# Will this change to a Trainium2 kernel pass its check?

The kernel runs 3 model parts in a row (loftr, wavlm, wan) on the 8 cores of one Trainium2 chip. It is written with Tile and Bass and kept as a source tree under src/, which a build step joins into one file. The check builds it, runs it in the instruction-level simulator with the race detector on, and compares the outputs with a reference. The source before the change passes.

## The change

~~~diff
--- a/src/loftr/attention.py
+++ b/src/loftr/attention.py
@@ -1,5 +1,6 @@
 from src.common.exchange import SWAP_COLUMNS
 from src.common.types import ACT, ALU, BF16, PART
+from src.common.warm import NS
 from src.loftr.config import FLOOR, TILES
 from src.loftr.qkv import GROUPS, Qkv, biases
 HEADS = ((0, slice(0, 64)), (1, slice(64, 128)))
@@ -116,6 +117,7 @@
     q.values(2)
     a.divide(0)
     a.values(1)
+    k.warm.fill(2 * NS)
     a.scores(2)
     a.roots(1)
     a.states(2)
--- a/src/loftr/config.py
+++ b/src/loftr/config.py
@@ -12,6 +12,6 @@
 )
 OWN_VECTORS = (("loftr_b_q", 1, 128, own_heads), ("loftr_b_k", 1, 128, own_heads))
 ROW_BIASES = ("b_o", "b_mdown", "b_mup")
-N_ROWS = 4
+N_ROWS = 128
 SHARDS = {}
 
--- a/src/loftr/load.py
+++ b/src/loftr/load.py
@@ -13,6 +13,7 @@
         k.nc.sync.dma_start(out=tile[:], in_=k.ins["loftr_x"][PART * i : PART * i + PART, :])
 def rows(k, batch):
     k.live["loftr.x"] = x = k.sbuf("loftr.x")
+    k.nc.gpsimd.memset(x[:], 0.0)
     for i in range(TILES):
         batch.add(x, x[CHUNK * i : CHUNK * i + CHUNK, :], k.ins["loftr_x"][own_tokens(k.pids[batch.queue], i), :])
 def small(k, batch):
--- a/src/loftr/mlp.py
+++ b/src/loftr/mlp.py
@@ -5,6 +5,7 @@
 from src.common.pipe import copy
 from src.common.transpose import columns_with_gain, rows_to_columns
 from src.common.types import ACT, ALU, BF16
+from src.common.warm import NS
 from src.loftr.config import EPS, N_ROWS, ROW_BIASES, TILES, TOKENS
 CHUNKS = (slice(0, 384), slice(384, 768))
 def row_index(name):
@@ -15,9 +16,10 @@
     t["loftr.x2_ps"] = banks = [k.psum([TOKENS, 384]) for _ in CHUNKS]
     for ps, at in zip(banks, CHUNKS):
         pick, row = row_bias(k, rows, N_ROWS, row_index("b_o"), at.start, at.stop, TOKENS)
-        started = accumulate(nc, ps[:], [(pick, row), (k.consts.ident[0:TOKENS, 0:TOKENS], x[:, at])], stop=False)
+        started = accumulate(nc, ps[:], [(pick, row), (k.consts.ident[:, 0:TOKENS], x[:, at])], stop=False)
     k.mark("loftr.mix + 1 us", started)
     start_up(k)
+    k.warm.fill(5 * NS)
     raw = k.small("ln80_raw", [TOKENS, 2, nc.vector.BN_STATS_DIM])
     for n, (ps, at) in enumerate(zip(banks, CHUNKS)):
         accumulate(nc, ps[:], [(mix[:, i, :], w[:, i, at]) for i in range(6)], start=False)
--- a/src/loftr/plan.py
+++ b/src/loftr/plan.py
@@ -12,7 +12,7 @@
     Buf("loftr.b_v", (128,), BF16, "start", "loftr.attn"),
     Buf("loftr.causal", (128,), BF16, "start", "loftr.attn"),
     Buf("loftr.x_all", (D,), BF16, "start", "loftr.attn", bufs=TILES),
-    Buf("loftr.x", (D,), BF16, "start", "loftr.out", rows=TOKENS),
+    Buf("loftr.x", (D,), BF16, "start", "loftr.out"),
     Buf("loftr.junk", (D,), BF16, "loftr.qkv", "loftr.qkv"),
     Buf("loftr.hT", (6, TILES * PART), BF16, "loftr.qkv", "loftr.attn"),
     Buf("loftr.e", (256,), F32, "loftr.qkv", "loftr.attn", bufs=4),
--- a/src/schedule.py
+++ b/src/schedule.py
@@ -31,7 +31,7 @@
         batch("tables", "sync", other_tables, wavlm_load.positions), fill(1),
     ),
     "loftr.up": (tables(GELU), mlp.up),
-    "loftr.down": (mlp.down, tables(LOGS), mlp.rows, turn_vectors, wavlm_load.gains, rope.tables),
+    "loftr.down": (mlp.down, tables(LOGS), mlp.rows, turn_vectors, wavlm_load.gains, rope.tables, fill(0.43)),
     "wavlm.qkv": (
         load("wavlm.w_o", "wavlm.w_up", "wavlm.w_down", "wan.w_mod/a", "wan.w_ck"), wavlm_qkv.qkv,
     ),
@@ -47,7 +47,7 @@
     ),
     "wavlm.mlp": (wavlm_mlp.mlp, close, opened("wan.x"), tables(LOGS)),
     "wan.mod": (
-        memory.values, load("wan.w_mod:1/b", "wan.w_v", "wan.w_up|0", "wan.w_up|2"), memory.key_roots, memory.scale_keys,
+        memory.values, load("wan.w_mod:1/b", "wan.w_v", "wan.w_up|0", "wan.w_up|2"), memory.key_roots, memory.scale_keys, fill(0.65),
     ),
     "wan.memory": (),
     "wavlm.reduce": (step(wavlm_mlp.reduce, fold.gain_and_bias),),
@@ -70,16 +70,16 @@
     "wan.rope": (rope.query_scale,),
     "wan.attn": (wan_attention.attend,),
     "wan.gates": (
-        arrived("wan.cv_hbm", "wan.ck_hbm"), load("wan.w_cq|1", "wan.w_cq|3"), memory.fetch, close,
-        load("wan.w_co|0", "wan.w_co|2", "wan.w_co|1", "wan.w_co|3", "wan.w_up|3"),
-        opened("wan.h2"), mod.gate2, step(mod.gain, 4), fill(1),
+        arrived("wan.mod/b", "wan.cv_hbm", "wan.ck_hbm"), mod.gate2, load("wan.w_cq|1", "wan.w_cq|3"), memory.fetch, close,
+        load("wan.w_co|0", "wan.w_co|2", "wan.w_co|1", "wan.w_co|3", "wan.w_up|3", "wan.w_down"),
+        opened("wan.h2"), step(mod.gain, 4), fill(1),
     ),
     "wan.out": (wan_out.out_projection,),
     "wan.queries": (cross.queries,),
     "wan.cross": (cross.cross,),
     "wan.crossout": (wan_out.cross_out,),
     "wan.gather": (
-        wan_out.gather_rows, close, fetched("wan.h2b"), load("wan.w_down"),
+        wan_out.gather_rows, close, fetched("wan.h2b"),
         opened("wan.parts"), mlp.send_output, enter.send_output, tables(GELU),
         mod.gate5, wan_mlp.bias_rows, fill(2.2),
     ),
--- a/src/wan/load.py
+++ b/src/wan/load.py
@@ -7,8 +7,8 @@
     Load("wan.w_mod:1/b", share=(768, 3072), gate="wavlm.parts + 3 us"), Load("wan.w_v", own=256), Load("wan.w_up|0"), Load("wan.w_up|2"),
     Load("wan.w_o|0", gate="wan.xT"), Load("wan.w_o|1", piece=768),
     Load("wan.w_o|2", gate="wan.stat_q_all"), Load("wan.w_o|3"), Load("wan.w_cq|0"), Load("wan.w_cq|2", piece=768), Load("wan.w_up|1"),
-    Load("wan.w_cq|1", gate="wan.mix_all"), Load("wan.w_cq|3"), *(Load(f"wan.w_co|{q}") for q in (0, 2, 1, 3)),
-    Load("wan.w_up|3"), Load("wan.w_down", rows=HTILE),
+    Load("wan.w_cq|1", gate="wan.mix + 1 us"), Load("wan.w_cq|3"), *(Load(f"wan.w_co|{q}") for q in (0, 2, 1, 3)),
+    Load("wan.w_up|3"), Load("wan.w_down", rows=HTILE, piece=384),
 ]
 def small(k, batch):
     nc, ins, t = k.nc, k.ins, k.live
--- a/src/wan/mod.py
+++ b/src/wan/mod.py
@@ -44,7 +44,9 @@
                 for part in (high, low):
                     lhs = part[:, f : f + 1].to_broadcast([128, TOKENS])
                     k.nc.tensor.matmul(ps[p, n, :], lhs, k.consts.ident, start=part is high, stop=part is low)
-        k.nc.vector.tensor_copy(gate[:, 384 * c : 384 * c + 384], ps[:].rearrange("p n c -> p (n c)"))
+        one = k.nc.vector.tensor_copy(gate[:, 384 * c : 384 * c + 384], ps[:].rearrange("p n c -> p (n c)"))
+        if c == 0:
+            k.mark("wan.mix + 1 us", one)
 def gate5(k):
     high, low = _two_parts(k, 5)
     k.live["wan.gate5"] = gate = k.sbuf("wan.gate5")
--- a/src/wan/plan.py
+++ b/src/wan/plan.py
@@ -16,7 +16,7 @@
     *quarters("cq", D, *[("wan.qk", "wan.queries"), ("wan.gates", "wan.queries")] * 2),
     *quarters("co", D, *[("wan.gates", "wan.crossout")] * 4),
     *quarters("up", HIDDEN, *[(first, "wan.up") for first in ("wan.mod", "wan.qk", "wan.mod", "wan.gates")]),
-    Buf("wan.w_down", (HTILES, D), BF16, "wan.gather", "wan.down"),
+    Buf("wan.w_down", (HTILES, D), BF16, "wan.gates", "wan.down"),
 ]
 EARLY = [
     Buf("wan.rows", (D,), BF16, "start", "wan.reduce"),
--- a/src/wavlm/attention.py
+++ b/src/wavlm/attention.py
@@ -28,6 +28,7 @@
         for head in range(2):
             for key in range(2):
                 k.nc.tensor.transpose(turned[:, head, key, :], p[:, head, key * 128 : (key + 1) * 128], k.consts.ident)
+        k.warm.fill(2 * NS if u == 3 else 0)
     def copy(self, u):
         b, i = divmod(u, 2)
         if i == 0:
--- a/src/wavlm/load.py
+++ b/src/wavlm/load.py
@@ -3,6 +3,7 @@
 from src.common.halves import HALVES
 from src.common.linear import row_pick
 from src.common.stream import Load
+from src.common.types import PART
 from src.wavlm.config import HALF, ROW_BIASES, ROW_GAINS, TOKENS
 LOADS = [Load(f"wavlm.w_{name}", own=128) for name in "qkv"] + [Load("wavlm.w_o", gate="loftr.y"), Load("wavlm.w_up"), Load("wavlm.w_down")]
 def small(k, batch):
@@ -13,6 +14,7 @@
         batch.add(rows, rows[i : i + 1, :], ins["wavlm_" + name].rearrange("(o c) -> o c", o=1))
     batch.add(rows, rows[2:3, 0:128], ins["wavlm_b_v"].rearrange("(o c) -> o c", o=1)[:, own_heads(k.pids[batch.queue], 128)])
     t["wavlm.gain_rows"] = gains = k.sbuf("wavlm.gain_rows")
+    nc.gpsimd.memset(gains[:], 0.0)
     for i, name in enumerate(ROW_GAINS):
         batch.add(gains, gains[i : i + 1, :], ins["wavlm_" + name].rearrange("(o c) -> o c", o=1))
     t["wavlm.kp"] = kp = k.sbuf("wavlm.kp")
@@ -23,7 +25,7 @@
         ps = k.psum([128, HALF])
         for h, p in HALVES:
             row = k.live["wavlm.gain_rows"][:, HALF * h : HALF * (h + 1)]
-            k.nc.tensor.matmul(ps[p, :], row_pick(k, len(ROW_GAINS), i, TOKENS), row, start=True, stop=True)
+            k.nc.tensor.matmul(ps[p, :], row_pick(k, PART, i, TOKENS), row, start=True, stop=True)
         k.nc.scalar.copy(gains[:, i, :], ps[:])
 def positions(k, batch):
     k.live["wavlm.pos"] = pos = k.sbuf("wavlm.pos")
--- a/src/wavlm/plan.py
+++ b/src/wavlm/plan.py
@@ -9,7 +9,7 @@
     Buf("wavlm.w_up", (6, HIDDEN), BF16, "wavlm.qkv", "wavlm.mlp"),
     Buf("wavlm.w_down", (3, D), BF16, "wavlm.qkv", "wavlm.mlp"),
     Buf("wavlm.rows", (D,), BF16, "start", "wavlm.reduce"),
-    Buf("wavlm.gain_rows", (D,), BF16, "start", "loftr.down", rows=4),
+    Buf("wavlm.gain_rows", (D,), BF16, "start", "loftr.down"),
     Buf("wavlm.gains", (4, HALF), BF16, "loftr.down", "wavlm.end"),
     Buf("wavlm.pos", (2, 2, 256), BF16, "start", "wavlm.attn"),
     Buf("wavlm.hT", (8, 6 * TOKENS), BF16, "loftr.qkv", "wavlm.qkv"),
~~~

## Review

Nothing of the schedule has been read yet. The change moves gate2 and the load of wan.w_down and adds two fills in src/schedule.py. What is the full order of stages and steps there?

~~~text
$ cat -n src/schedule.py | sed -n '1,80p'
1	from concourse import mybir
2	from src.common import consts, halves, vectors, warm
3	from src.common.kernel import Kernel
4	from src.common.stages import STAGES
5	from src.common.steps import arrived, batch, close, fetched, fill, ident, load, make_pairs, opened, other_tables, step, tables, turn_vectors, vectors_of
6	from src.loftr import attention, load as loftr_load, mlp, plan as loftr_plan
7	from src.wan import attention as wan_attention, cross, enter, fold, load as wan_load, memory, mlp as wan_mlp, mod
8	from src.wan import out as wan_out, plan as wan_plan, qkv as wan_qkv, rope
9	from src.wavlm import attention as wavlm_attention, load as wavlm_load, mlp as wavlm_mlp, out as wavlm_out
10	from src.wavlm import plan as wavlm_plan, qkv as wavlm_qkv
11	PLAN = [*consts.BUFS, *halves.BUFS, *warm.BUFS, *vectors.BUFS, *loftr_plan.BUFS, *wavlm_plan.BUFS, *wan_plan.BUFS]
12	LOADS = [*loftr_load.LOADS, *wavlm_load.LOADS, *wan_load.LOADS]
13	EXCHANGES = {**loftr_plan.EXCHANGES, **wavlm_plan.EXCHANGES, **wan_plan.EXCHANGES}
14	SHARED = {**loftr_plan.SHARED, **wavlm_plan.SHARED, **wan_plan.SHARED}
15	ORDERED = {getattr(mybir.EngineType, e) for e in ("SP", "PE", "DVE", "Activation", "Pool")}
16	LOGS, GELU = "natural_log_exp_and_others", "gelu_apprx_tanh_and_others"
17	WORK = {
18	    "start": (
19	        loftr_load.tokens, tables(LOGS), batch("first", "scalar", ident, vectors_of("first"), loftr_load.small),
20	        load("loftr.w_k"), batch("own", "sync", vectors_of("own"), loftr_load.own), load("loftr.w_q", "loftr.w_v", "loftr.w_o"),
21	        batch("rows", "gpsimd", loftr_load.rows), load("loftr.w_mup:0", "loftr.w_mup:1"),
22	        batch("later", "sync", vectors_of("later"), wavlm_load.small, wan_load.small, wan_load.angles),
23	        opened("loftr.mix"), fill(4),
24	    ),
25	    "loftr.qkv": (attention.heads,),
26	    "loftr.attn": (
27	        attention.attend, opened("loftr.y"),
28	    ),
29	    "loftr.out": (
30	        mlp.out_projection, load("loftr.w_mdown:0", "loftr.w_mdown:1", "wavlm.w_q", "wavlm.w_k", "wavlm.w_v"),
31	        batch("tables", "sync", other_tables, wavlm_load.positions), fill(1),
32	    ),
33	    "loftr.up": (tables(GELU), mlp.up),
34	    "loftr.down": (mlp.down, tables(LOGS), mlp.rows, turn_vectors, wavlm_load.gains, rope.tables),
35	    "wavlm.qkv": (
36	        load("wavlm.w_o", "wavlm.w_up", "wavlm.w_down", "wan.w_mod/a", "wan.w_ck"), wavlm_qkv.qkv,
37	    ),
38	    "wavlm.attn": (
39	        wavlm_attention.attend, batch("memory", "sync", wan_load.memory, gate="wavlm.mix_all"), load("wan.w_k"),
40	        opened("wavlm.h2"), wavlm_mlp.fold, fill(0.65),
41	    ),
42	    "wavlm.out": (wavlm_out.out_projection,),
43	    "wavlm.gather": (
44	        wavlm_out.gather_rows, arrived("wavlm.h2T"),
45	        tables(GELU), mod.silu, memory.columns, wavlm_out.residual_rows, load("wan.w_mod:0/b", "wan.w_cv", "wan.w_q"),
46	        memory.keys, step(mod.modulation, "a"), step(mod.send, "a"), memory.key_sums, step(rope.send_stats, "cstat"), make_pairs,
47	    ),
48	    "wavlm.mlp": (wavlm_mlp.mlp, close, opened("wan.x"), tables(LOGS)),
49	    "wan.mod": (
50	        memory.values, load("wan.w_mod:1/b", "wan.w_v", "wan.w_up|0", "wan.w_up|2"), memory.key_roots, memory.scale_keys,
51	    ),
52	    "wan.memory": (),
53	    "wavlm.reduce": (step(wavlm_mlp.reduce, fold.gain_and_bias),),
54	    "wavlm.end": (),
55	    "wan.x": (enter.enter,),
56	    "wan.values": (
57	        step(fold.weights, "k"), step(fold.weights, "q"), load("wan.w_o|0", "wan.w_o|1"), fold.column_biases, step(mod.modulation, "b"),
58	        step(fold.weights, "v"), fold.row_bias,
59	    ),
60	    "wan.qk": (
61	        wan_qkv.rows_copy, step(wan_qkv.project, "k", 0), step(wan_qkv.project, "k", 1), step(wan_qkv.stats, "k"), step(rope.turn, "k", 0),
62	        step(rope.send_stats, "stat_k"), step(memory.send, "cv"), step(memory.send, "ck"), step(mod.send, "b"),
63	        step(wan_qkv.project, "q", 0), step(rope.turn, "k", 1), step(wan_qkv.project, "q", 1), step(wan_qkv.stats, "q"), step(rope.turn, "q", 0),
64	        step(rope.send_stats, "stat_q"), arrived("wan.stat_k_all", "wan.stat_q_all"),
65	        load("wan.w_o|2", "wan.w_o|3", "wan.w_cq|0", "wan.w_cq|2", "wan.w_up|1"), enter.residual,
66	    ),
67	    "wan.v": (
68	        step(rope.turn, "q", 1), rope.key_scale, step(wan_qkv.values, (0, 1, 2)), step(rope.scale_key, 0), step(rope.scale_key, 1),
69	    ),
70	    "wan.rope": (rope.query_scale,),
71	    "wan.attn": (wan_attention.attend,),
72	    "wan.gates": (
73	        arrived("wan.cv_hbm", "wan.ck_hbm"), load("wan.w_cq|1", "wan.w_cq|3"), memory.fetch, close,
74	        load("wan.w_co|0", "wan.w_co|2", "wan.w_co|1", "wan.w_co|3", "wan.w_up|3"),
75	        opened("wan.h2"), mod.gate2, step(mod.gain, 4), fill(1),
76	    ),
77	    "wan.out": (wan_out.out_projection,),
78	    "wan.queries": (cross.queries,),
79	    "wan.cross": (cross.cross,),
80	    "wan.crossout": (wan_out.cross_out,),
~~~

The schedule's first 80 lines were shown: wan.gates opens with arrived, then the load of wan.w_cq|1 at line 73, and gate2 at line 75. The gate of the load of wan.w_cq|1 is set in src/wan/load.py and resolved elsewhere. How does src/common/stream.py choose queues, gates and pieces?

~~~text
$ cat -n src/common/stream.py | sed -n '1,58p'
1	import re
2	from dataclasses import dataclass
3	from src.common.order import after
4	from src.common.own import own_heads, own_share
5	from src.common.types import PART
6	RING = 8
7	PIECE = 1536
8	@dataclass(frozen=True)
9	class Load:
10	    buf: str
11	    own: int = 0
12	    share: tuple = ()
13	    rows: int = PART
14	    gate: str = ""
15	    piece: int = PIECE
16	class Batch:
17	    def __init__(self, k, queue, name):
18	        self.k, self.queue, self.name, self.items, self.tiles = k, queue, name, [], []
19	    def add(self, tile, out, src):
20	        self.items.append((out, src))
21	        if not any(tile is t for t in self.tiles):
22	            self.tiles.append(tile)
23	    def issue(self, gate=""):
24	        k = self.k
25	        sem = k.tc.alloc_semaphore("batch_" + self.name)
26	        with k.tc.tile_critical(name="batch_" + self.name, done={(sem, 16 * len(self.items)): self.tiles}) as section:
27	            for out, src in self.items:
28	                self.queue.dma_start(out=out, in_=src).then_inc(sem, 16)
29	        if gate:
30	            after(k.tc, section, k.exchange.sent[gate], "the exchange has the DMA engines to itself")
31	class Stream:
32	    def __init__(self, k, loads):
33	        self.k, self.loads, self.count = k, {load.buf: load for load in loads}, 0
34	        self.ring = [k.tc.alloc_semaphore(f"stream{i}") for i in range(RING)]
35	    def issue(self, *names):
36	        for name in names:
37	            self._issue(self.loads.pop(name))
38	    def _issue(self, load):
39	        k = self.k
40	        sem, self.count = self.ring[self.count % RING], self.count + 1
41	        k.live[load.buf] = tile = k.sbuf(load.buf)
42	        name, kind, part = re.fullmatch(r"([^/:|]+)([:|]?)(\d?)(?:/.*)?", load.buf).groups()
43	        src = k.ins[name.replace(".", "_")].rearrange("(k p) n -> p k n", p=load.rows)
44	        if load.share:
45	            src = src[:, :, own_share(k.pid, *load.share)]
46	        if load.own:
47	            src = src[:, :, own_heads(k.pid, load.own)]
48	        if kind:
49	            n = src.shape[1] // {":": 2, "|": 4}[kind]
50	            src = src[:, n * int(part) : n * (int(part) + 1), :]
51	        n = -(-src.shape[2] // load.piece)
52	        width = src.shape[2] // n
53	        with k.tc.tile_critical(name="load_" + re.sub(r"\W", "_", load.buf), done={(sem, 16 * n): [tile]}) as section:
54	            for lo in range(0, n * width, width):
55	                at = slice(lo, lo + width)
56	                k.nc.sync.dma_start(out=tile[0 : load.rows, :, at], in_=src[:, :, at]).then_inc(sem, 16)
57	        if load.gate:
58	            after(k.tc, section, k.exchange.sent[load.gate], "the exchange has the DMA engines to itself")
~~~

The change alters the row counts given to row_pick, which src/common/linear.py may define. What slices does it take?

~~~text
$ cat -n src/common/linear.py | sed -n '1,9p'
1	def accumulate(nc, out, pairs, start=True, stop=True):
2	    last = len(pairs) - 1
3	    for i, (lhsT, rhs) in enumerate(pairs):
4	        one = nc.tensor.matmul(out, lhsT, rhs, start=start and i == 0, stop=stop and i == last)
5	    return one
6	def row_pick(k, n_rows, row, tokens):
7	    return k.consts.ident[0:n_rows, row : row + 1].to_broadcast([n_rows, tokens])
8	def row_bias(k, rows_tile, n_rows, row, lo, hi, tokens):
9	    return row_pick(k, n_rows, row, tokens), rows_tile[0:n_rows, lo:hi]
~~~

The change alters mod.gate2 and its place in the stage. What do src/wan/mod.py lines 1 to 57 read and write?

~~~text
$ cat -n src/wan/mod.py | sed -n '1,57p'
1	from src.common.exchange import SLOTS
2	from src.common.halves import HALVES
3	from src.common.pipe import copy
4	from src.common.types import ACT, ALU, BF16, F32
5	from src.wan.config import TILES, TOKENS
6	PARTS = {"a": (3, "wan_b_mod"), "b": (6, "wan_b_mod+")}
7	def silu(k):
8	    nc, cond = k.nc, k.vectors["wan_cond"]
9	    half, k.live["wan.silu"] = k.small("wan_half", [128, TILES]), k.sbuf("wan.silu")
10	    nc.scalar.activation(half[:], cond, ACT.Tanh, scale=0.5)
11	    nc.vector.tensor_scalar(half[:], half[:], 1.0, 0.5, op0=ALU.add, op1=ALU.mult)
12	    nc.vector.tensor_tensor(k.live["wan.silu"][:], half[:], cond, ALU.mult)
13	def modulation(k, part):
14	    nc, t, (tiles, bias) = k.nc, k.live, PARTS[part]
15	    w = [t["wan.w_mod/a"]] if part == "a" else [t[f"wan.w_mod:{n}/b"] for n in range(2)]
16	    x, ps, n = t["wan.silu"], k.psum([128, tiles]), TILES // len(w)
17	    for m in range(tiles):
18	        for i in range(TILES):
19	            nc.tensor.matmul(ps[:, m : m + 1], w[i // n][:, i % n, m * 128 : (m + 1) * 128], x[:, i : i + 1], start=i == 0, stop=i == TILES - 1)
20	    t["wan.mod_own/" + part] = own = k.sbuf("wan.mod_own/" + part)
21	    nc.vector.tensor_tensor(own[:], ps[:], k.vectors[bias], ALU.add)
22	def send(k, part):
23	    all_cores = k.live["wan.mod/" + part][:].rearrange("p (r m) -> p r m", r=8)
24	    k.exchange.send("wan.mod/" + part, SLOTS, k.live["wan.mod_own/" + part][:], all_cores)
25	def vector(k, i):
26	    part, at = ("a", i) if i < 2 else ("b", i - 2)
27	    return k.live["wan.mod/" + part][:, TILES * at : TILES * at + TILES]
28	def gain(k, i):
29	    k.live[f"wan.gain{i}"] = gain = k.scratch.tile([128, TILES], F32, name=f"wan_gain{i}", tag=f"wan_gain{i}", bufs=1)
30	    k.nc.vector.tensor_scalar_add(gain[:], vector(k, i), 1.0)
31	def _two_parts(k, i):
32	    high, low = k.small("wan_high", [128, TILES], BF16), k.small("wan_low", [128, TILES], BF16)
33	    k.nc.vector.tensor_copy(high[:], vector(k, i))
34	    k.nc.vector.tensor_tensor(low[:], vector(k, i), high[:], ALU.subtract)
35	    return high, low
36	def gate2(k):
37	    high, low = _two_parts(k, 2)
38	    k.live["wan.gate2"] = gate = k.sbuf("wan.gate2")
39	    for c in range(2):
40	        ps = k.psum([128, 3, 128])
41	        for n in range(3):
42	            for h, p in HALVES:
43	                f = 6 * h + 3 * c + n
44	                for part in (high, low):
45	                    lhs = part[:, f : f + 1].to_broadcast([128, TOKENS])
46	                    k.nc.tensor.matmul(ps[p, n, :], lhs, k.consts.ident, start=part is high, stop=part is low)
47	        k.nc.vector.tensor_copy(gate[:, 384 * c : 384 * c + 384], ps[:].rearrange("p n c -> p (n c)"))
48	def gate5(k):
49	    high, low = _two_parts(k, 5)
50	    k.live["wan.gate5"] = gate = k.sbuf("wan.gate5")
51	    for c in range(4):
52	        ps = k.psum([128, 3, 128])
53	        for n in range(3):
54	            for part in (high, low):
55	                lhs = part[:, 3 * c + n : 3 * c + n + 1].to_broadcast([128, 128])
56	                k.nc.tensor.matmul(ps[:, n, :], lhs, k.consts.ident, start=part is high, stop=part is low)
57	        copy(k.nc.scalar if c % 2 else k.nc.vector, gate[:, 384 * c : 384 * c + 384], ps[:].rearrange("p n c -> p (n c)"))
~~~

Those files show row_pick takes ident rows 0 to n_rows. Open hazards: unwritten rows at N_ROWS 128, memset against batch loads, the new gate's wait cycle, and the arrived order. How does src/common/exchange.py wait?

~~~text
$ cat -n src/common/exchange.py | sed -n '1,52p'
1	from src.common.types import BF16, CORES
2	GROUP = [list(range(CORES))]
3	class Exchange:
4	    def __init__(self, k, buffers, shared):
5	        self.k, self.buffers, self.shared = k, buffers, shared
6	        self.arrived = {}
7	        self.sent = {}
8	        self.open_name = None
9	    def open(self, name, stream=None):
10	        k = self.k
11	        for b in self.buffers[name]:
12	            k.live[b] = self._in_hbm(b) if b in self.shared else k.sbuf(b)
13	        outs = [self._all(b) for b in self.buffers[name]]
14	        self.open_name, self.block = name, k.tc.collective(replica_groups=GROUP, shared_outs=outs, sems=len(outs), stream=stream)
15	        self.cc = self.block.__enter__()
16	        self.incs = {b: (sem, 0) for b, sem in zip(self.buffers[name], self.cc.sems)}
17	    def _in_hbm(self, name):
18	        return self.k.nc.dram_tensor(name.replace(".", "_"), list(self.shared[name]), BF16, addr_space="Shared")
19	    def _all(self, name):
20	        return self.k.live[name][:, :] if name in self.shared else self.k.live[name][:]
21	    def send(self, buf, form, src, dst=None, **more):
22	        name = self.buffers[self.open_name][buf] if isinstance(buf, int) else buf
23	        dst, (sem, inc) = self.k.live[name][:] if dst is None else dst, self.incs[name]
24	        self.incs[name] = sem, inc + self.cc.remote_dma_broadcast_einops(dst, src, remote_sem=sem, **form, **more)
25	        self.sent[self.open_name] = self.sent[name] = self.cc.last_trigger
26	    def wait(self, *names):
27	        for name in names:
28	            wait = self.cc.wait_inc(*self.incs.pop(name), acquire=[self._all(name)])
29	            self.arrived.setdefault(self.open_name, wait)
30	            self.arrived[name] = wait
31	    def close(self):
32	        self.wait(*self.incs)
33	        self.block.__exit__(None, None, None)
34	        self.open_name = None
35	SLOTS = dict(repeat="R p c -> S p R c")
36	ROWS = dict(repeat="R (j t) c -> S (R j) t c")
37	TILE_MAJOR_ROWS = dict(repeat="R (t j) c -> S (R j) t c")
38	SWAP_COLUMNS = dict(rearrange="R p S c -> S p R c")
39	SWAP_ROWS = dict(rearrange="R (S j) c -> S (R j) c")
40	SWAP_TILE_ROWS = dict(rearrange="R (S j) t c -> S (R j) t c")
41	def gather(k, name, src):
42	    k.exchange.send(name + "_hbm", SLOTS, src, k.live[name + "_hbm"][:, :].rearrange("p (r c) -> p r c", r=CORES))
43	def fetch(k, name):
44	    k.live[name] = tile = k.sbuf(name)
45	    k.nc.sync.dma_start(out=tile[:].rearrange("p r c -> p (r c)"), in_=k.live[name + "_hbm"][:, :])
46	def by_token(rows, tiles):
47	    return rows[:, :].rearrange("(t m) c -> m t c", t=tiles)
48	def store(k, queue, out, rows):
49	    n = out.shape[1] // 2
50	    with k.tc.If(k.pids[queue] == 0):
51	        for at in (slice(0, n), slice(n, 2 * n)):
52	            queue.dma_start(out=out[:, at], in_=rows[:, at])
~~~

The change sets N_ROWS to 128, and row_pick then reads 128 rows. Which rows tile does src/loftr/load.py allocate, and is the whole of it written?

~~~text
$ cat -n src/loftr/load.py | sed -n '1,30p'
1	from src.common.consts import causal_table
2	from src.common.own import own_heads, own_tokens
3	from src.common.stream import Load
4	from src.common.types import CHUNK, PART
5	from src.loftr.config import D, N_ROWS, ROW_BIASES, TILES
6	LOADS = [
7	    *(Load(f"loftr.w_{name}", own=128) for name in "kqv"), Load("loftr.w_o"), Load("loftr.w_mup:0"), Load("loftr.w_mup:1"),
8	    Load("loftr.w_mdown:0", gate="loftr.mix + 1 us"), Load("loftr.w_mdown:1"),
9	]
10	def tokens(k):
11	    k.live["loftr.x_all"] = [k.sbuf("loftr.x_all") for _ in range(TILES)]
12	    for i, tile in enumerate(k.live["loftr.x_all"]):
13	        k.nc.sync.dma_start(out=tile[:], in_=k.ins["loftr_x"][PART * i : PART * i + PART, :])
14	def rows(k, batch):
15	    k.live["loftr.x"] = x = k.sbuf("loftr.x")
16	    for i in range(TILES):
17	        batch.add(x, x[CHUNK * i : CHUNK * i + CHUNK, :], k.ins["loftr_x"][own_tokens(k.pids[batch.queue], i), :])
18	def small(k, batch):
19	    nc, t = k.nc, k.live
20	    t["loftr.rows"], t["loftr.causal"] = rows, mask = k.sbuf("loftr.rows"), k.sbuf("loftr.causal")
21	    nc.gpsimd.memset(rows[0:N_ROWS, :], 0.0)
22	    for i, name in enumerate(ROW_BIASES):
23	        src = k.ins["loftr_" + name].rearrange("(o c) -> o c", c=D)
24	        batch.add(rows, rows[i : i + src.shape[0], :], src)
25	    batch.add(mask, mask[:], nc.inline_tensor(causal_table(), name="loftr_causal")[:, :])
26	    t["loftr.v"] = v = k.sbuf("loftr.v")
27	    nc.gpsimd.memset(v[:], 1.0)
28	def own(k, batch):
29	    k.live["loftr.b_v"] = row = k.sbuf("loftr.b_v")
30	    batch.add(row, row[0:1, :], k.ins["loftr_b_v"].rearrange("(o c) -> o c", o=1)[:, own_heads(k.pids[batch.queue], 128)])
~~~

The change adds a memset on wavlm.gain_rows ahead of DMA writes. What else does src/wavlm/load.py do with that tile?

~~~text
$ cat -n src/wavlm/load.py | sed -n '1,35p'
1	import concourse.bass as bass
2	from src.common.own import HEAD_CORES, own_heads
3	from src.common.halves import HALVES
4	from src.common.linear import row_pick
5	from src.common.stream import Load
6	from src.wavlm.config import HALF, ROW_BIASES, ROW_GAINS, TOKENS
7	LOADS = [Load(f"wavlm.w_{name}", own=128) for name in "qkv"] + [Load("wavlm.w_o", gate="loftr.y"), Load("wavlm.w_up"), Load("wavlm.w_down")]
8	def small(k, batch):
9	    nc, ins, t = k.nc, k.ins, k.live
10	    t["wavlm.rows"] = rows = k.sbuf("wavlm.rows")
11	    nc.gpsimd.memset(rows[0:3, :], 0.0)
12	    for i, name in enumerate(ROW_BIASES):
13	        batch.add(rows, rows[i : i + 1, :], ins["wavlm_" + name].rearrange("(o c) -> o c", o=1))
14	    batch.add(rows, rows[2:3, 0:128], ins["wavlm_b_v"].rearrange("(o c) -> o c", o=1)[:, own_heads(k.pids[batch.queue], 128)])
15	    t["wavlm.gain_rows"] = gains = k.sbuf("wavlm.gain_rows")
16	    for i, name in enumerate(ROW_GAINS):
17	        batch.add(gains, gains[i : i + 1, :], ins["wavlm_" + name].rearrange("(o c) -> o c", o=1))
18	    t["wavlm.kp"] = kp = k.sbuf("wavlm.kp")
19	    nc.gpsimd.memset(kp[:], 0.0)
20	def gains(k):
21	    k.live["wavlm.gains"] = gains = k.sbuf("wavlm.gains")
22	    for i in range(len(ROW_GAINS)):
23	        ps = k.psum([128, HALF])
24	        for h, p in HALVES:
25	            row = k.live["wavlm.gain_rows"][:, HALF * h : HALF * (h + 1)]
26	            k.nc.tensor.matmul(ps[p, :], row_pick(k, len(ROW_GAINS), i, TOKENS), row, start=True, stop=True)
27	        k.nc.scalar.copy(gains[:, i, :], ps[:])
28	def positions(k, batch):
29	    k.live["wavlm.pos"] = pos = k.sbuf("wavlm.pos")
30	    bias = k.ins["wavlm_pos_bias"]
31	    first = (k.pids[batch.queue] % HEAD_CORES) * 2 * 1023
32	    for head in range(2):
33	        for i in range(2):
34	            at = first + head * 1023 + 384 - 128 * i
35	            batch.add(pos, pos[:, i, head, :], bass.AP(tensor=bias, offset=at, ap=[[1, 128], [1, 256]]))
~~~

Rows 0:N_ROWS of loftr.rows are memset at src/loftr/load.py line 21, and mod/b is in the wan.x exchange whose close follows gate2. gate2's new slot and new SP gate now precede close. Where does the library define when sent tiles are freed and where wait_inc stands?

~~~text
$ grep -rnE 'def (wait_inc|collective|remote_dma_broadcast_einops|last_trigger|tile_critical|__exit__|__enter__|add_manual_dep|manual_schedule)|last_trigger|wait_inc|shared_outs' lib/concourse
(library or docs, not printed)
~~~

The loads, w_down among them, take the 8 semaphores of the ring in turn. Which docs lines say how done counts on a reused semaphore are ordered, and when sent tiles are freed?

~~~text
$ grep -rnE 'done=|reus(e|ed|ing) .*semaphore|semaphore.*reus|wait_inc|acquire=|tile_critical' docs
(library or docs, not printed)
~~~

The grep pointed to 02-tile.md lines 118 to 160 for sections with done, where values count from the section's entry. What do lines 136 to 170 say about sections that share a semaphore, and about unlisted memory?

~~~text
$ cat -n docs/trainium-docs/programming-models/02-tile.md | sed -n '118,172p'
(library or docs, not printed)
~~~

Page 02-tile.md lines 147 to 157 show counts from entry, and that, in a section with done=, an increment made by this core on a listed semaphore is held until the count of the section before it is full, so the ring reuse by w_down is ordered. Where does concourse/tile.py describe TileCollectiveContext, sources of sends, and acquire?

~~~text
$ grep -rnE 'class TileCollectiveContext|def wait_inc|acquire=|local_sem|reuse.*src|source.*(read|overwrit)|at the exit|block_collective|every send' lib/concourse/tile.py
(library or docs, not printed)
~~~

The grep pointed to lib/concourse/tile.py lines 603 to 806: on one of a block's own semaphores, not a kept one, wait_inc executes nothing itself unless block_collective is set. What do lines 728 to 806 demand of the order between a wait, other waits and the close, for mod/b waited early?

~~~text
$ cat -n lib/concourse/tile.py | sed -n '728,806p'
(library or docs, not printed)
~~~

Lines 728 to 806 of lib/concourse/tile.py show that wait_inc on one of a block's own semaphores, not a kept one, and without block_collective executes nothing itself; a buffer named in acquire= is not read or written by later work of the same core until the arrivals are in, and some further instructions are held too. Still open: exact arena offsets and total, and the bodies of both attention.py files around the new fills. Does the changed kernel pass with these weighed as likely harmless?

## Verdict

1. The change widens contractions to 128 rows, adds memsets and fills, loads wan.w_down earlier, and gates wan.w_cq|1 on gate2.
2. Unwritten rows: loftr/load.py line 21 clears rows[0:N_ROWS], now 128 rows. loftr.x and gain_rows get full memsets before their batches. Batch.issue uses done, and Tile makes body DMAs wait for earlier work on their tiles; ident rows past the pick contribute zero.
3. gate2 on mod/b: arrived now names wan.mod/b before gate2. Its send stands in wan.qk (schedule.py line 62), and Exchange.wait pops each name it has waited for, so close can take the remaining names.
4. New mark: gate2's first copy is traced before the load of wan.w_cq|1, so after finds it. The copy needs mod/b, sent earlier; no later SP work feeds it in the lines read. A cycle is unlikely.
5. Ring of 8: the load order is unchanged. Each piece adds 16, in all the listed value 16 * n; this core's increment on the listed semaphore is held until the count of the section before it is full.
6. Memory: Buf wan.w_down now starts at wan.gates. This is the heaviest risk: the total was not worked out and stays open, but likely fits.
7. The attention fills were not opened in their surroundings; a fill inside a section stays open, likely harmless.

Forecast: passes.

## The check

~~~text
tile_stack_loftr_wavlm_wan.py: 47 modules, 2119 lines
Relative error of output 0 in the simulator: 3.004e-03
Relative error of output 1 in the simulator: 8.234e-03
Relative error of output 2 in the simulator: 7.903e-03
1 passed
~~~

## What the pass rests on

The changed kernel passed, so the open points on arena total and fills came out harmless. gate2 now stands before close, and the name wan.mod/b in arrived is what declares its arrival before that read. Does taking this name away let gate2 read the buffer unordered with the peers' writes?

The name wan.mod/b in arrived of wan.gates declares, through acquire, that later reads of that buffer wait for the peers' sends. gate2 reads it through vector(k, 2) before close. Without the name, close declares the arrival after gate2's reads are traced, so nothing announced ahead of the two DVE instructions in _two_parts makes them wait for the arrivals of wan.mod/b. The kernel should fail with a data race between the peers' remote writes into wan.mod/b and the DVE read.

~~~diff
--- a/src/schedule.py
+++ b/src/schedule.py
@@ -70,7 +70,7 @@
     "wan.rope": (rope.query_scale,),
     "wan.attn": (wan_attention.attend,),
     "wan.gates": (
-        arrived("wan.mod/b", "wan.cv_hbm", "wan.ck_hbm"), mod.gate2, load("wan.w_cq|1", "wan.w_cq|3"), memory.fetch, close,
+        arrived("wan.cv_hbm", "wan.ck_hbm"), mod.gate2, load("wan.w_cq|1", "wan.w_cq|3"), memory.fetch, close,
         load("wan.w_co|0", "wan.w_co|2", "wan.w_co|1", "wan.w_co|3", "wan.w_up|3", "wan.w_down"),
         opened("wan.h2"), step(mod.gain, 4), fill(1),
     ),
~~~

The build likely accepts it, and the run stops in the race detector with a RaceCondition on wan_mod_b between a remote DMA write and a DVE read in gate2: a data race.

~~~text
tile_stack_loftr_wavlm_wan.py: 47 modules, 2119 lines
E   concourse.bass_interp.WorkerRaceCondition: Worker process crashed during simulation: 1 (exit code 1), 2 (exit code 1), 3 (exit code 1), 4 (exit code 1), 5 (exit code 1), 6 (exit code 1), 7 (exit code 1), 8 (exit code 1)
E   Worker 1 raised bass_rust.RaceCondition: Multi-core race on wan_mod_b_1498: prior op issued by core 0, current op issued by core 0 (detected on core 0)
E   READ(wan_mod_b_1498) without proper synchronization with prior op WRITE(wan_mod_b_1498) that updates collective_3_88 to 18, but this READ only waited on collective_3_88 >= 16.
E   Prior Instruction I-1866 :  PL RemoteDMABroadcastHostgenTriggerAnt wait:S[DMAHOSTGEN0_88]>=64 out=[dt.float32@wan_mod_b_1498_set:[[48, 128], [1, 48]]] in=[dt.float32@wan_mod_own_b_1803_set:[[6, 128], [1, 6]]] contiguous_bytes=24 remote_sem=124 remote_sem_name=collective_3_88 local_sem_update=SyncUpdate(sync_type='semaphore', id=139, ant_name='DMAHOSTGEN0_88', update_mode='sem-add-imm', update_value=16, update_reg=None) src_stride_d=0 src_stride_i=262144 src_stride_j=0 dst_stride_s=24 dst_stride_i=262144 dst_stride_j=0 dim_i=128 dim_j=1 dst_shared=False cce=0 cce_dtype=0 replica_group_size=8 port_peer_only=False  layer=timed_kernel/wan.qk
E   Current Instruction I-2158 : DVE TensorCopy wait:S[DMAHOSTGEN0_88]>=80 out=[dt.bfloat16@wan_high_2156_set:[[12, 128], [1, 12]]] in=[dt.float32@wan_mod_b_1498_set:[[48, 128], [1, 12]]]  update:S[DVE_88]++1 layer=timed_kernel/wan.gates
E   Prior WRITE AP: PhysicalAccessPattern(ap=[[48, 128], [1, 6]], offset=0, dtype=dt.float32, dynamic_ap_info=None, memref='wan_mod_b_1498', memsetref='wan_mod_b_1498_set', shape_register=None, bass_ap=None)
E   Current READ AP: PhysicalAccessPattern(ap=[[48, 128], [1, 12]], offset=0, dtype=dt.float32, dynamic_ap_info=None, memref='wan_mod_b_1498', memsetref='wan_mod_b_1498_set', shape_register=None, bass_ap=None)
E   Shadow view of prior WRITE:1354
E   Shadow view of current READ:1454
E   Prior Instruction Traceback:
E     File "test_sim_stack_loftr_wavlm_wan.py", line 1161, in test_tile_stack_loftr_wavlm_wan
E       _rtest()
E     File "test_sim_stack_loftr_wavlm_wan.py", line 867, in test_tile_stack_loftr_wavlm_wan
E       _ret = tile_stack_loftr_wavlm_wan_kernel(tc, ins, outs)
E     File "src/main.py:8, in tile_stack_loftr_wavlm_wan_kernel
E       schedule__run(tc, ins, outs)
E     File "src/schedule.py:103, in schedule__run
E       work(k)
E     File "src/common/steps.py:18, in <lambda>
E       return lambda k: work(k, *args)
E     File "src/wan/mod.py:24, in wan_mod__send
E       k.exchange.send("wan.mod/" + part, common_exchange__SLOTS, k.live["wan.mod_own/" + part][:], all_cores)
E     File "src/common/exchange.py:24, in send
E       self.incs[name] = sem, inc + self.cc.remote_dma_broadcast_einops(dst, src, remote_sem=sem, **form, **more)
E     File "concourse/tile.py", line 989, in remote_dma_broadcast_einops
E     File "concourse/bass.py", line 830, in remote_dma_broadcast_einops
E   Current Instruction Traceback:
E     File "test_sim_stack_loftr_wavlm_wan.py", line 1161, in test_tile_stack_loftr_wavlm_wan
E       _rtest()
E     File "test_sim_stack_loftr_wavlm_wan.py", line 867, in test_tile_stack_loftr_wavlm_wan
E       _ret = tile_stack_loftr_wavlm_wan_kernel(tc, ins, outs)
E     File "src/main.py:8, in tile_stack_loftr_wavlm_wan_kernel
E       schedule__run(tc, ins, outs)
E     File "src/schedule.py:103, in schedule__run
E       work(k)
E     File "src/wan/mod.py:37, in wan_mod__gate2
E       high, low = wan_mod___two_parts(k, 2)
E     File "src/wan/mod.py:33, in wan_mod___two_parts
E       k.nc.vector.tensor_copy(high[:], wan_mod__vector(k, i))
E   caused by RuntimeError: in instruction I-2158: OpDebugInfo(OpDebugInfoData { op_name: None, tensorizer_id: None, filename: Some("tile_stack_loftr_wavlm_wan.py"), lineno: Some(1187), bass_funcname: Some("wan_mod___two_parts"), kernel_name: Some("test_tile_stack_loftr_wavlm_wan:timed_kernel/wan.gates"), 
E   (The other workers' errors are in this exception's `raised`, and on stderr.)
1 failed
~~~

## Why

In src/schedule.py the change moves mod.gate2 ahead of close in wan.gates and adds wan.mod/b to arrived, which announces that buffer's arrival before gate2 reads it. The changed kernel passed. With that one name taken away, the run stopped with a RaceCondition: the DVE TensorCopy in _two_parts read wan_mod_b having waited only for collective_3_88 >= 16, while the prior remote write, issued by core 0 itself, updates it to 18. The runs do not isolate the memsets, the 128-row contractions, the new mark, the fills or the earlier load of wan.w_down. In these sources, gate2 held where the arrival of wan.mod/b was announced ahead of it, by close before the change and by arrived after it, and raced where only a later close announced it.

Read before the verdict: src/schedule.py:1-80, src/common/stream.py:1-58, src/common/linear.py:1-9, src/wan/mod.py:1-57, src/common/exchange.py:1-52, src/loftr/load.py:1-30, src/wavlm/load.py:1-35, docs/trainium-docs/programming-models/02-tile.md:118-172, lib/concourse/tile.py:728-806.
